# Will this change to a Trainium2 kernel pass its check?

The kernel runs 3 model parts in a row (qwen306, citri, f5) on the 8 cores of one Trainium2 chip. It is written with Tile and Bass and kept as a source tree under src/, which a build step joins into one file. The check builds it, runs it in the instruction-level simulator with the race detector on, and compares the outputs with a reference. The source before the change passes.

## The change

~~~diff
--- a/src/qwen306/attn.py
+++ b/src/qwen306/attn.py
@@ -14,11 +14,13 @@
     top = stat[:, N_MAX + h : N_MAX + h + 1]
     softmax.row_max(nc, top, ps[:, :end])
     nc.vector.tensor_scalar(k.sb("q.diag", j % 2)[:, h, :], k.consts.ident[:], top, None, ALU.mult)
+def next_bank(k):
+    k.turn_st += 1
+    return B_ST[k.turn_st % len(B_ST)]
 def weigh(k, j, g):
     nc, qkt, pt = k.nc, k.sb("q.qkt"), k.sb("q.pt", j % 2)
     n = min(2, j + 1 - g)
-    ps = k.bank(B_ST[(k.turn_st) % len(B_ST)], [P, n, HEADS, P], F32, "st")
-    k.turn_st += 1
+    ps = k.bank(next_bank(k), [P, n, HEADS, P], F32, "st")
     for i in range(n):
         key = g + i
         nc.tensor.matmul(ps[:, i], lhsT=qkt[:, 2, key * P : (key + 1) * P], rhs=qkt[:, 0:2, j * P : (j + 1) * P], start=True, stop=False)
--- a/src/qwen306/boot.py
+++ b/src/qwen306/boot.py
@@ -12,11 +12,12 @@
     for n, _, _ in WEIGHTS:
         w = k.sb(f"q.w{n}")
         burst(k, f"w{n}", [(w, w[:], k.ins[f"qwen306_w_{n}"][:, :].rearrange("(p k) c -> p k c", k=KT))])
+def load_gains(k):
+    rows = k.sb("q.rows")
+    burst(k, "gains", [(rows, rows[:, at : at + size], k.ins[f"qwen306_{n}"][:].unsqueeze(0)) for n, at, size in GAINS], k.nc.scalar)
 def load_tables(k):
-    raw, rows = k.sb("q.raw"), k.sb("q.rows")
-    moves = [(rows, rows[:, at : at + size], k.ins[f"qwen306_{n}"][:].unsqueeze(0)) for n, at, size in GAINS]
-    moves += [(raw, raw[:, i, :, :], k.ins[f"qwen306_{n}"][:, :].rearrange("(p r) c -> p r c", p=P)) for i, n in enumerate(("cos", "sin"))]
-    burst(k, "tables", moves)
+    raw = k.sb("q.raw")
+    burst(k, "tables", [(raw, raw[:, i, :, :], k.ins[f"qwen306_{n}"][:, :].rearrange("(p r) c -> p r c", p=P)) for i, n in enumerate(("cos", "sin"))])
 def load_own(k, pid):
     nc, x, own = k.nc, k.ins["qwen306_x"], k.sb("q.own")
     nc.sync.dma_start(own[:LEN_B, :], x[bass.ds(pid * LEN_B + FIRST_B, LEN_B), :])
--- a/src/qwen306/pipeline.py
+++ b/src/qwen306/pipeline.py
@@ -2,49 +2,53 @@
 from src.common.types import ENG
 from src.qwen306 import attn, boot, proj, qkv
 from src.qwen306.config import B_EARLY, B_GRAM, B_QKV, B_TURN, B_XT, HEADS, TILES
-AHEAD = 4
+AHEAD = 3
 def prologue(k):
     warm.hold(k, B_TURN, 6)
+    qkv.turn_x(k, 0, B_XT[0])
+    qkv.row_scale(k, 0, B_GRAM)
+    warm.hold(k, B_TURN, 8)
+    boot.spread_gains(k)
+    boot.fold_gain(k)
+    qkv.scale_rows(k, 0, qkv.project(k, 0, B_EARLY[0]))
+    qkv.turn_x(k, 1, B_XT[1])
+    qkv.row_scale(k, 1, B_GRAM)
+    boot.turn_rows(k)
+    ps = qkv.project(k, 1, B_EARLY[2])
+    boot.turn_columns(k)
+    qkv.scale_rows(k, 1, ps)
+    qkv.turn_x(k, 2, B_XT[2])
+    qkv.row_scale(k, 2, B_GRAM)
+    qkv.turn_x(k, 3, B_XT[0])
+    qkv.scale_rows(k, 2, qkv.project(k, 2, B_EARLY[0]))
+    qkv.row_scale(k, 3, B_GRAM)
+    qkv.turn_x(k, 4, B_XT[1])
     for j in range(2):
-        qkv.turn_x(k, j, B_XT[j])
-        qkv.row_scale(k, j, B_GRAM)
-    boot.spread_gains(k)
-    boot.turn_rows(k)
-    boot.fold_gain(k)
-    for j in range(AHEAD):
-        ps = qkv.project(k, j, B_EARLY[0])
-        if j == 0:
-            boot.turn_columns(k)
-        qkv.scale_rows(k, j, ps)
-        qkv.turn_x(k, j + 2, B_XT[j % 3])
-        if j + 2 <= AHEAD:
-            qkv.row_scale(k, j + 2, B_GRAM)
-        if j >= 2:
-            qkv.rope(k, j - 2)
-            qkv.turn_qk(k, j - 2)
+        qkv.rope(k, j)
+        qkv.turn_qk(k, j)
     for h in range(HEADS):
         attn.scores(k, 0, h)
 def step(k, j):
-    ahead = j + 1 < TILES
-    if ahead:
+    groups = list(range(0, j + 1, 2))
+    if j + 1 < TILES:
         attn.scores(k, j + 1, 0)
-    if j + 2 < TILES:
-        qkv.rope(k, j + 2)
-    groups = list(range(0, j + 1, 2))
     for g in groups[:2]:
         attn.weigh(k, j, g)
-    if ahead:
+    if j + 1 < TILES:
         attn.scores(k, j + 1, 1)
     for g in groups[2:]:
         attn.weigh(k, j, g)
+    if j:
+        attn.turn_mix(k, j - 1)
+    ps = qkv.project(k, j + AHEAD, B_QKV) if j + AHEAD < TILES else None
     if j + 2 < TILES:
+        qkv.rope(k, j + 2)
         qkv.turn_qk(k, j + 2)
+    if ps:
+        qkv.scale_rows(k, j + AHEAD, ps)
     attn.mix(k, j)
-    if j + AHEAD < TILES:
-        qkv.scale_rows(k, j + AHEAD, qkv.project(k, j + AHEAD, B_QKV))
-    attn.turn_mix(k, j)
     if j + AHEAD + 1 < TILES:
-        qkv.row_scale(k, j + AHEAD + 1, B_QKV)
+        qkv.row_scale(k, j + AHEAD + 1, attn.next_bank(k))
     if j + AHEAD + 2 < TILES:
         qkv.turn_x(k, j + AHEAD + 2, B_TURN)
 def run(k):
@@ -55,7 +59,7 @@
     with k.tc.manual_schedule(engines={ENG.PE, ENG.Activation, ENG.DVE}):
         for j in range(TILES):
             step(k, j)
-            if j == 2:
+            if j == 3:
                 proj.send_early(k, x)
     proj.send_late(k, x)
     warm.hold(k, B_QKV, 14)
--- a/src/schedule.py
+++ b/src/schedule.py
@@ -62,10 +62,11 @@
     with k.tc.manual_schedule(engines={ENG.SP, ENG.Pool, ENG.DVE}):
         warm.start(k)
         k.consts = consts.Consts(k)
+        q_boot.load_gains(k)
         q_boot.load_x(k, range(1))
+        q_boot.load_weights(k)
+        q_boot.load_x(k, range(1, 2))
         q_boot.load_tables(k)
-        q_boot.load_x(k, range(1, 2))
-        q_boot.load_weights(k)
         q_boot.load_x(k, range(2, q_config.TILES))
         for j in range(q_config.TILES):
             k.nc.gpsimd.memset(k.sb("q.qkv", j)[:, 512:513], 1.0)
~~~

## Review

The change reorders the attention pipeline, lowers AHEAD from 4 to 3 and splits the boot loads. What do the old prologue, step and run functions in src/qwen306/pipeline.py contain in full?

~~~text
$ cat -n src/qwen306/pipeline.py | sed -n '1,70p'
1	from src.common import warm
2	from src.common.types import ENG
3	from src.qwen306 import attn, boot, proj, qkv
4	from src.qwen306.config import B_EARLY, B_GRAM, B_QKV, B_TURN, B_XT, HEADS, TILES
5	AHEAD = 4
6	def prologue(k):
7	    warm.hold(k, B_TURN, 6)
8	    for j in range(2):
9	        qkv.turn_x(k, j, B_XT[j])
10	        qkv.row_scale(k, j, B_GRAM)
11	    boot.spread_gains(k)
12	    boot.turn_rows(k)
13	    boot.fold_gain(k)
14	    for j in range(AHEAD):
15	        ps = qkv.project(k, j, B_EARLY[0])
16	        if j == 0:
17	            boot.turn_columns(k)
18	        qkv.scale_rows(k, j, ps)
19	        qkv.turn_x(k, j + 2, B_XT[j % 3])
20	        if j + 2 <= AHEAD:
21	            qkv.row_scale(k, j + 2, B_GRAM)
22	        if j >= 2:
23	            qkv.rope(k, j - 2)
24	            qkv.turn_qk(k, j - 2)
25	    for h in range(HEADS):
26	        attn.scores(k, 0, h)
27	def step(k, j):
28	    ahead = j + 1 < TILES
29	    if ahead:
30	        attn.scores(k, j + 1, 0)
31	    if j + 2 < TILES:
32	        qkv.rope(k, j + 2)
33	    groups = list(range(0, j + 1, 2))
34	    for g in groups[:2]:
35	        attn.weigh(k, j, g)
36	    if ahead:
37	        attn.scores(k, j + 1, 1)
38	    for g in groups[2:]:
39	        attn.weigh(k, j, g)
40	    if j + 2 < TILES:
41	        qkv.turn_qk(k, j + 2)
42	    attn.mix(k, j)
43	    if j + AHEAD < TILES:
44	        qkv.scale_rows(k, j + AHEAD, qkv.project(k, j + AHEAD, B_QKV))
45	    attn.turn_mix(k, j)
46	    if j + AHEAD + 1 < TILES:
47	        qkv.row_scale(k, j + AHEAD + 1, B_QKV)
48	    if j + AHEAD + 2 < TILES:
49	        qkv.turn_x(k, j + AHEAD + 2, B_TURN)
50	def run(k):
51	    k.turn_st = 0
52	    with k.tc.manual_schedule(engines={ENG.PE, ENG.Activation, ENG.DVE, ENG.Pool}):
53	        prologue(k)
54	    x = proj.open_exchange(k)
55	    with k.tc.manual_schedule(engines={ENG.PE, ENG.Activation, ENG.DVE}):
56	        for j in range(TILES):
57	            step(k, j)
58	            if j == 2:
59	                proj.send_early(k, x)
60	    proj.send_late(k, x)
61	    warm.hold(k, B_QKV, 14)
62	    x.close()
~~~

The old prologue turns x tiles 0 to 5 and scales rows 0 to 4, and the old step calls turn_mix(j) at line 45, before row_scale and turn_x. The new step calls turn_mix(j - 1), and the shown loop gives no call for the last tile. What do scores, weigh, mix and turn_mix read and write?

~~~text
$ cat -n src/qwen306/attn.py | sed -n '1,80p'
1	from src.common import softmax
2	from src.common.types import ACT, ALU, F32, P
3	from src.qwen306.config import B_PV, B_S, B_ST, B_TURN, HEAD, HEADS
4	N_MAX, N_INV = 8, 10
5	def scores(k, j, h):
6	    nc, qkt, stat, end = k.nc, k.sb("q.qkt"), k.sb("q.stat", j), (j + 1) * P
7	    one = end <= 512
8	    ps = k.bank(B_S + h if one else B_S, [P, 512 if one else 1024], F32, "s")
9	    query = qkt[:, h, j * P : end]
10	    for c in range(0, end, 512):
11	        e = min(end, c + 512)
12	        nc.tensor.matmul(ps[:, c:e], lhsT=query, rhs=qkt[:, 2, c:e], start=True, stop=e < end)
13	    nc.tensor.matmul(ps[:, j * P : end], lhsT=k.consts.ident[:], rhs=k.consts.causal[:], start=False, stop=True)
14	    top = stat[:, N_MAX + h : N_MAX + h + 1]
15	    softmax.row_max(nc, top, ps[:, :end])
16	    nc.vector.tensor_scalar(k.sb("q.diag", j % 2)[:, h, :], k.consts.ident[:], top, None, ALU.mult)
17	def weigh(k, j, g):
18	    nc, qkt, pt = k.nc, k.sb("q.qkt"), k.sb("q.pt", j % 2)
19	    n = min(2, j + 1 - g)
20	    ps = k.bank(B_ST[(k.turn_st) % len(B_ST)], [P, n, HEADS, P], F32, "st")
21	    k.turn_st += 1
22	    for i in range(n):
23	        key = g + i
24	        nc.tensor.matmul(ps[:, i], lhsT=qkt[:, 2, key * P : (key + 1) * P], rhs=qkt[:, 0:2, j * P : (j + 1) * P], start=True, stop=False)
25	        if key == j:
26	            nc.tensor.matmul(ps[:, i], lhsT=k.consts.ident[:], rhs=k.consts.causal_t[:], start=False, stop=False)
27	        nc.tensor.matmul(ps[:, i], lhsT=k.consts.ones[:], rhs=k.sb("q.diag", j % 2)[:], start=False, stop=True)
28	    nc.scalar.activation(pt[:, g : g + n], ps[:], ACT.Exp)
29	def mix(k, j):
30	    nc, pt, stat, out = k.nc, k.sb("q.pt", j % 2), k.sb("q.stat", j), k.sb("q.mixrow", j % 2)
31	    ps = k.bank(B_PV, [P, HEADS, HEAD + 1], F32, "pv")
32	    for h in range(HEADS):
33	        for i in range(j + 1):
34	            nc.tensor.matmul(ps[:, h, :], lhsT=pt[:, i, h, :], rhs=k.sb("q.qkv", i)[:, 384:513], start=i == 0, stop=i == j)
35	    inv = stat[:, N_INV : N_INV + HEADS]
36	    nc.vector.reciprocal(inv, ps[:, :, HEAD])
37	    for h in range(HEADS):
38	        nc.scalar.activation(out[:, h, :], ps[:, h, :HEAD], ACT.Copy, scale=inv[:, h : h + 1])
39	def turn_mix(k, j):
40	    nc, row = k.nc, k.sb("q.mixrow", j % 2)
41	    ps = k.bank(B_TURN, [P, HEADS, P], k.sb("q.mixrow").dtype, "mixt")
42	    for h in range(HEADS):
43	        nc.tensor.transpose(ps[:, h, :], row[:, h, :], k.consts.ident[:])
44	    nc.vector.tensor_copy(k.sb("q.mix")[:, :, j * P : (j + 1) * P], ps[:])
~~~

The last tile stays open: the old step calls turn_mix(j), the new one turn_mix(j - 1). Do send_early or send_late in src/qwen306/proj.py turn the last mix, and which tiles do they send?

~~~text
$ cat -n src/qwen306/proj.py | sed -n '1,80p'
1	from src.common.exchange import Exchange
2	from src.common.matmul import accumulate, flip
3	from src.common.norms import inv_sqrt, mean_square
4	from src.common.types import ALU, F32, P
5	from src.qwen306.config import B_H2, B_PROJ, EPS, FIRST_B, KT, LEN_B, WIDTH
6	WORD = "R p h (S t) -> S p (R h) t"
7	def open_exchange(k):
8	    every = k.sb("q.mixall")
9	    return Exchange(k, "mix", [every[:, :, LEN_B:], every[:, :, :LEN_B]])
10	def send_early(k, x):
11	    x.send(k.sb("q.mix")[:, :, :FIRST_B], scatter=WORD)
12	def send_late(k, x):
13	    x.send(k.sb("q.mix")[:, :, FIRST_B:], scatter=WORD)
14	def project(k):
15	    nc, every, x1 = k.nc, k.sb("q.mixall"), k.sb("q.x1")
16	    ps = k.bank(B_PROJ, [P, WIDTH], F32, "wo")
17	    for n in range(2):
18	        col = slice(512 * n, 512 * n + 512)
19	        accumulate(nc, ps[:, col], [(every[:, c, :], k.stream.take(f"q.wo{c // 4}")[:, c % 4, col]) for c in range(16)])
20	        nc.vector.tensor_tensor(x1[:, col], ps[:, col], k.sb("q.own")[:, col], ALU.add)
21	    for i in range(4):
22	        k.stream.done(f"q.wo{i}")
23	def norm(k):
24	    nc, x1, h2, stat = k.nc, k.sb("q.x1"), k.sb("q.h2"), k.sb("q.stat2")
25	    mean_square(nc, stat[:, 0:1], x1[:], WIDTH, k.sb("q.waste")[:])
26	    inv_sqrt(k, stat[:, 1:2], stat[:, 0:1], EPS)
27	    nc.vector.tensor_scalar(h2[:], x1[:], stat[:, 1:2], None, ALU.mult)
28	    ps = flip(k, B_H2, [h2[:, i * P : (i + 1) * P] for i in range(KT)], P, "h2t")
29	    for i in range(KT):
30	        nc.vector.tensor_scalar(k.sb("q.h2t")[:, i, :], ps[:, i, :], k.vec.col("qwen306_g_m", i), None, ALU.mult)
~~~

src/qwen306/proj.py holds no turn of the mix: send_late at line 13 reads q.mix from FIRST_B on, and send_early reads up to FIRST_B. What are TILES, FIRST_B, LEN_B and the bank numbers?

~~~text
$ cat -n src/qwen306/config.py | sed -n '1,80p'
1	NAME = "qwen306"
2	TOKENS, WIDTH, HIDDEN = 1024, 1024, 3072
3	HEADS, HEAD = 2, 128
4	TILES, KT = TOKENS // 128, WIDTH // 128
5	FIRST_B, LEN_B, LEN_A = 384, 80, 48
6	SCALE, EPS = 0.088388348, 1e-6
7	COLS = ("core_a", "core_b", "hbm")
8	SHARDS = {"qwen306_w_q": (None, COLS), "qwen306_w_k": (None, COLS), "qwen306_w_v": (None, COLS)}
9	B_S, B_ST, B_PV, B_QKV, B_TURN = 0, (2, 3, 4), 5, 6, 7
10	B_XT, B_EARLY, B_GRAM = (2, 3, 4), (6, 0, 1), 5
11	B_PROJ, B_H2, B_GATE, B_UP, B_HID, B_DOWN = 6, 4, (0, 2), (1, 3), (4, 5), 6
12	VECTORS = [("qwen306_g_m", 8)]
~~~

The lines of src/qwen306/proj.py left open whether another file turns the last mix tile. Which lines of src name turn_mix, turn_st, q.mix, q.mixrow, send_early, send_late or AHEAD?

~~~text
$ grep -rnE 'turn_mix|turn_st|q\.mix|send_early|send_late|AHEAD|mixrow' src
src/qwen306/proj.py:8:    every = k.sb("q.mixall")
src/qwen306/proj.py:10:def send_early(k, x):
src/qwen306/proj.py:11:    x.send(k.sb("q.mix")[:, :, :FIRST_B], scatter=WORD)
src/qwen306/proj.py:12:def send_late(k, x):
src/qwen306/proj.py:13:    x.send(k.sb("q.mix")[:, :, FIRST_B:], scatter=WORD)
src/qwen306/proj.py:15:    nc, every, x1 = k.nc, k.sb("q.mixall"), k.sb("q.x1")
src/qwen306/attn.py:20:    ps = k.bank(B_ST[(k.turn_st) % len(B_ST)], [P, n, HEADS, P], F32, "st")
src/qwen306/attn.py:21:    k.turn_st += 1
src/qwen306/attn.py:30:    nc, pt, stat, out = k.nc, k.sb("q.pt", j % 2), k.sb("q.stat", j), k.sb("q.mixrow", j % 2)
src/qwen306/attn.py:39:def turn_mix(k, j):
src/qwen306/attn.py:40:    nc, row = k.nc, k.sb("q.mixrow", j % 2)
src/qwen306/attn.py:41:    ps = k.bank(B_TURN, [P, HEADS, P], k.sb("q.mixrow").dtype, "mixt")
src/qwen306/attn.py:44:    nc.vector.tensor_copy(k.sb("q.mix")[:, :, j * P : (j + 1) * P], ps[:])
src/qwen306/plan.py:25:    p.add("q.mixrow", [P, HEADS, HEAD], BF16, b, z, copies=2)
src/qwen306/plan.py:26:    p.add("q.mix", [P, HEADS, TOKENS], BF16, b, z)
src/qwen306/plan.py:27:    p.add("q.mixall", [P, 16, P], BF16, b, "q_proj")
src/qwen306/pipeline.py:5:AHEAD = 4
src/qwen306/pipeline.py:14:    for j in range(AHEAD):
src/qwen306/pipeline.py:20:        if j + 2 <= AHEAD:
src/qwen306/pipeline.py:43:    if j + AHEAD < TILES:
src/qwen306/pipeline.py:44:        qkv.scale_rows(k, j + AHEAD, qkv.project(k, j + AHEAD, B_QKV))
src/qwen306/pipeline.py:45:    attn.turn_mix(k, j)
src/qwen306/pipeline.py:46:    if j + AHEAD + 1 < TILES:
src/qwen306/pipeline.py:47:        qkv.row_scale(k, j + AHEAD + 1, B_QKV)
src/qwen306/pipeline.py:48:    if j + AHEAD + 2 < TILES:
src/qwen306/pipeline.py:49:        qkv.turn_x(k, j + AHEAD + 2, B_TURN)
src/qwen306/pipeline.py:51:    k.turn_st = 0
src/qwen306/pipeline.py:59:                proj.send_early(k, x)
src/qwen306/pipeline.py:60:    proj.send_late(k, x)
src/f5/attn.py:37:    nc, pt, v, inv, row, out = k.nc, k.sb("f.pt"), k.sb("f.v"), k.sb("f.inv"), k.sb("f.mixrow"), k.sb("f.mix")
src/f5/plan.py:29:    p.add("f.mixrow", [P, TILES, P], BF16, "f_attn")
~~~

config.py gives TILES 1024 // 128 = 8 and FIRST_B 384, and the grep names attn.py line 44 as the writer of q.mix, with one caller in pipeline.py. The new prologue uses qkv functions in a new order, and the new step gives row_scale a bank of B_ST. What do turn_x, row_scale, project, scale_rows, rope and turn_qk read and write?

~~~text
$ cat -n src/qwen306/qkv.py | sed -n '1,80p'
1	from src.common.matmul import accumulate, flip
2	from src.common.norms import inv_sqrt, mean_square
3	from src.common.types import ACT, ALU, F32, P
4	from src.qwen306.config import B_TURN, EPS, HEAD, KT, WIDTH
5	S_MS, S_R, H_MS, H_R = 0, 1, 2, 5
6	def row_scale(k, j, bank):
7	    nc, stat, xt = k.nc, k.sb("q.stat", j), k.sb("q.xt", j)
8	    ps = k.bank(bank, [P, P], F32, "gram")
9	    accumulate(nc, ps[:], [(xt[:, i, :], xt[:, i, :]) for i in range(KT)])
10	    square = stat[:, S_MS : S_MS + 1]
11	    nc.vector.scalar_tensor_tensor(k.sb("q.waste")[:, :P], ps[:], 1.0 / WIDTH, k.consts.ident[:], ALU.mult, ALU.mult, accum_out=square)
12	    inv_sqrt(k, stat[:, S_R : S_R + 1], square, EPS)
13	def turn_x(k, j, bank):
14	    x = k.sb("q.x", j)[:].rearrange("t (p i) -> t i p", i=KT)
15	    ps = flip(k, bank, [x[:, i, :] for i in range(KT)], P, "xt")
16	    k.nc.vector.tensor_copy(k.sb("q.xt", j)[:], ps[:])
17	def project(k, j, bank):
18	    xt, w = k.sb("q.xt", j), k.sb("q.wqkv")
19	    ps = k.bank(bank, [P, 512], F32, "qkv")
20	    accumulate(k.nc, ps[:], [(xt[:, i, :], w[:, i, :]) for i in range(KT)])
21	    return ps
22	def scale_rows(k, j, ps):
23	    stat, qkv = k.sb("q.stat", j), k.sb("q.qkv", j)
24	    k.nc.scalar.activation(qkv[:, :512], ps[:], ACT.Copy, scale=stat[:, S_R : S_R + 1])
25	    for h in range(3):
26	        mean_square(k.nc, stat[:, H_MS + h : H_MS + h + 1], qkv[:, h * HEAD : (h + 1) * HEAD], HEAD, k.sb("q.waste")[:, :HEAD])
27	    inv_sqrt(k, stat[:, H_R : H_R + 3], stat[:, H_MS : H_MS + 3], EPS)
28	def rope(k, j):
29	    nc, stat, qkv, gain, trig = k.nc, k.sb("q.stat", j), k.sb("q.qkv", j), k.sb("q.gain"), k.sb("q.trig")
30	    work, out = k.sb("q.rope", j % 2), k.sb("q.roped", j % 2)
31	    for h in range(3):
32	        part = slice(h * HEAD, (h + 1) * HEAD)
33	        nc.vector.scalar_tensor_tensor(work[:, 0, part], qkv[:, part], stat[:, H_R + h : H_R + h + 1], gain[:, h, :], ALU.mult, ALU.mult)
34	    halves = lambda ap: ap.rearrange("p (h s c) -> p h s c", h=3, s=2)
35	    src, straight, cross, turned = (halves(ap) for ap in (work[:, 0, :], work[:, 1, :], work[:, 2, :], out[:]))
36	    cos, sin = (trig[:, j, i, :].unsqueeze(1).to_broadcast([P, 3, 64]) for i in range(2))
37	    for s, op in ((0, ALU.subtract), (1, ALU.add)):
38	        nc.vector.tensor_tensor(straight[:, :, s, :], src[:, :, s, :], cos, ALU.mult)
39	        nc.vector.tensor_tensor(cross[:, :, s, :], src[:, :, 1 - s, :], sin, ALU.mult)
40	        nc.vector.tensor_tensor(turned[:, :, s, :], straight[:, :, s, :], cross[:, :, s, :], op)
41	def turn_qk(k, j):
42	    out = k.sb("q.roped", j % 2)
43	    ps = flip(k, B_TURN, [out[:, h * HEAD : (h + 1) * HEAD] for h in range(3)], P, "qkt")
44	    k.nc.scalar.activation(k.sb("q.qkt")[:, :, j * P : (j + 1) * P], ps[:], ACT.Copy)
~~~

The pipeline sends q.mix through an Exchange, and send_late at line 13 of proj.py reads the last columns. How does Exchange.send read its source?

~~~text
$ cat -n src/common/exchange.py | sed -n '1,80p'
1	from concourse.libnrt import ArmIdentity, get_dma_mask_from_physical, logical_to_physical_core_id
2	from src.common.types import CORES, ENG
3	ALL = [list(range(CORES))]
4	NODE = 128
5	class Exchange:
6	    def __init__(self, k, name, outs):
7	        self.k, self.name, self.outs = k, name, outs
8	        self.flow = k.tc.collective(replica_groups=ALL, shared_outs=outs, sems=len(outs))
9	        self.handle = self.flow.__enter__()
10	        self.due, self.sent = {}, 0
11	    def send(self, in_, gather=None, scatter=None):
12	        i, self.sent = self.sent, self.sent + 1
13	        word = {"repeat": gather} if gather else {"rearrange": scatter}
14	        self.due[i] = self.handle.remote_dma_broadcast_einops(self.outs[i], in_, remote_sem=self.handle.sems[i], **word)
15	    def deliver(self, moves):
16	        i, self.sent = self.sent, self.sent + 1
17	        sem, out = self.handle.sems[i], self.outs[i]
18	        for arm in self.k.tc.SwitchCoreId([ENG.Pool], n=NODE):
19	            me, first = arm.logical % CORES, arm.logical - arm.logical % CORES
20	            place = [int(logical_to_physical_core_id(first + r)) for r in range(CORES)]
21	            if not moves[me]:
22	                self.handle.wait_entry_barrier(synchronizes=[out])
23	            for rank, dst, src in moves[me]:
24	                at, wires = ArmIdentity(place[rank], n=NODE).pa, get_dma_mask_from_physical(int(arm), place[rank])
25	                self.handle.remote_dma(dst, src, remote_sem=sem, pid=at.pnc, routing_id=at.rid, dma_engine_mask=wires)
26	            due = sum(get_dma_mask_from_physical(place[r], int(arm)).bit_count() for r in range(CORES) for m in moves[r] if m[0] == me)
27	            if due:
28	                self.handle.wait_inc(sem, due, acquire=[out])
29	    def receive(self, i, hold=False):
30	        self.handle.wait_inc(self.handle.sems[i], self.due.pop(i), acquire=[self.outs[i]], block_collective=hold)
31	    def close(self):
32	        for i in sorted(self.due):
33	            self.receive(i)
34	        self.flow.__exit__(None, None, None)
~~~

The last tile of q.mix may be read without a write. Which lines in lib report a read of unwritten or replaced memory, at build or in the simulator?

~~~text
$ grep -rnE 'uninit|unwritten|never written|before (any )?write|not written|poison|without a writer' lib/concourse
(library or docs, not printed)
~~~

The grep pointed to timeline_sim.py line 176, a switch for uninitialized reads, and to bass_interp.py for memory filled with 0xFF. Which lines of lib/concourse name uninitialized reads?

~~~text
$ grep -rnE '[Uu]ninitiali[sz]ed' lib/concourse
(library or docs, not printed)
~~~

The grep pointed to bass_interp_rust.pyi line 453 for the switch of uninitialized reads. Does that stub say at which granularity a stale tensor counts as unwritten?

~~~text
$ cat -n lib/concourse/bass_interp_rust.pyi | sed -n '440,500p'
(library or docs, not printed)
~~~

The stub at lines 461 to 465 says that with the switch on, its default, a read raises if it meets bytes that nothing wrote or that belong to another tensor; turning the switch off is meant for runs that do not test data values. The unwritten last columns of q.mix weigh most. Does the check stop at the read by send_late?

## Verdict

1. The change sets AHEAD to 3, reorders the prologue, moves the row_scale of the step to a B_ST bank, loads the gains on nc.scalar, sends early after j == 3, and replaces turn_mix(k, j) by turn_mix(k, j - 1) under "if j".
2. Tile inputs: the new prologue turns x 0 to 4 and scales and projects 0 to 2; it also scales row 3. Step j projects j + 3, scales row j + 4 and turns x j + 5, so each follows its producer. rope(j + 2) follows scale_rows(j + 2). This point is closed.
3. Early send: q.mix columns below FIRST_B = 384 are tiles 0 to 2. turn_mix(2) now stands in step 3, before the send. This point is closed.
4. Last tile: TILES = 8, so the last turn in the loop is turn_mix(6). The grep over src shows attn.py line 44 as the writer of q.mix and one caller, in pipeline.py; the change adds none after the loop. Columns 896 to 1023 stay unwritten, yet send_late (proj.py line 13) reads columns 384 to 1023.
5. Before, pipeline.py line 45 wrote them. By bass_interp_rust.pyi lines 461 to 465, a read of bytes that nothing wrote raises while the switch is on, as it is by default. This weighs most: bad read.

Forecast: bad read.

## The check

~~~text
tile_stack_qwen306_citri_f5.py: 41 modules, 1386 lines
E   concourse.bass_interp.WorkerFailure: Worker process crashed during simulation: 3 (exit code 1), 4 (exit code 1), 7 (exit code 1), 8 (exit code 1)
E   Worker 3 raised RuntimeError: Attempt to read data for sbuf tensor q_mix_0_104_671 (id: 76) accessed memory that's partially uninitialized [len(self.mem_ids) = 205]
E   caused by RuntimeError: in instruction I-1155: OpDebugInfo(OpDebugInfoData { op_name: None, tensorizer_id: None, filename: Some("tile_stack_qwen306_citri_f5.py"), lineno: Some(233), bass_funcname: Some("common_exchange__Exchange.send"), kernel_name: Some("test_tile_stack_qwen306_citri_f5:timed_kernel"), 
E   (The other workers' errors are in this exception's `raised`, and on stderr.)
1 failed
~~~

## Finding the cause

The run stopped with a RuntimeError on q_mix_0_104_671 as partially uninitialized, in Exchange.send. Which exact lines of the changed run function surround the loop and the sends?

~~~text
$ cat -n src/qwen306/pipeline.py | sed -n '30,66p'
30	        attn.scores(k, 0, h)
31	def step(k, j):
32	    groups = list(range(0, j + 1, 2))
33	    if j + 1 < TILES:
34	        attn.scores(k, j + 1, 0)
35	    for g in groups[:2]:
36	        attn.weigh(k, j, g)
37	    if j + 1 < TILES:
38	        attn.scores(k, j + 1, 1)
39	    for g in groups[2:]:
40	        attn.weigh(k, j, g)
41	    if j:
42	        attn.turn_mix(k, j - 1)
43	    ps = qkv.project(k, j + AHEAD, B_QKV) if j + AHEAD < TILES else None
44	    if j + 2 < TILES:
45	        qkv.rope(k, j + 2)
46	        qkv.turn_qk(k, j + 2)
47	    if ps:
48	        qkv.scale_rows(k, j + AHEAD, ps)
49	    attn.mix(k, j)
50	    if j + AHEAD + 1 < TILES:
51	        qkv.row_scale(k, j + AHEAD + 1, attn.next_bank(k))
52	    if j + AHEAD + 2 < TILES:
53	        qkv.turn_x(k, j + AHEAD + 2, B_TURN)
54	def run(k):
55	    k.turn_st = 0
56	    with k.tc.manual_schedule(engines={ENG.PE, ENG.Activation, ENG.DVE, ENG.Pool}):
57	        prologue(k)
58	    x = proj.open_exchange(k)
59	    with k.tc.manual_schedule(engines={ENG.PE, ENG.Activation, ENG.DVE}):
60	        for j in range(TILES):
61	            step(k, j)
62	            if j == 3:
63	                proj.send_early(k, x)
64	    proj.send_late(k, x)
65	    warm.hold(k, B_QKV, 14)
66	    x.close()
~~~

Lines 41 and 42 of the changed pipeline.py turn tile j - 1 in step j, and lines 59 to 64 hold no turn between the loop and send_late. Does one turn of tile TILES - 1 after the loop, still in the manual schedule, let the check pass?

The message names q_mix_0_104_671, the tile q.mix, and Exchange.send as its reader, with part of the read uninitialized. The change replaced attn.turn_mix(k, j), which stood in step before row_scale and turn_x, by attn.turn_mix(k, j - 1) under "if j" (src/qwen306/pipeline.py lines 41 and 42). The loop at lines 60 and 61 runs j from 0 to 7, since TILES is 1024 // 128 = 8, so tiles 0 to 6 are turned. Line 44 of attn.py writes columns j * 128 to (j + 1) * 128 of q.mix, so columns 896 to 1023 get no write. After the loop, send_late (proj.py line 13) sends the columns from FIRST_B = 384 to 1023. mix(7) had filled q.mixrow, but nothing carried that row into q.mix.

~~~diff
--- a/src/qwen306/pipeline.py
+++ b/src/qwen306/pipeline.py
@@ -61,6 +61,7 @@
             step(k, j)
             if j == 3:
                 proj.send_early(k, x)
+        attn.turn_mix(k, TILES - 1)
     proj.send_late(k, x)
     warm.hold(k, B_QKV, 14)
     x.close()
~~~

With the last turn added after the loop, q.mix is fully written before send_late reads it, and the check likely passes. The bank order and the gains burst on nc.scalar remain points that were not closed by reading.

~~~text
tile_stack_qwen306_citri_f5.py: 41 modules, 1387 lines
Relative error of output 0 in the simulator: 3.323e-03
Relative error of output 1 in the simulator: 3.894e-03
Relative error of output 2 in the simulator: 4.718e-03
1 passed
~~~

## Why

In src/qwen306/pipeline.py the change replaced attn.turn_mix(k, j) by attn.turn_mix(k, j - 1) under "if j". With TILES = 8 the loop ends at j = 7, so only tiles 0 to 6 are turned, and columns 896 to 1023 of q.mix get no write. send_late in proj.py sends columns 384 to 1023. The first run raised "partially uninitialized" on q_mix_0_104_671 in Exchange.send. Adding only attn.turn_mix(k, TILES - 1) after the loop, with the rest of the change kept, gave "1 passed", which isolates the missing turn. In these runs the check failed where send_late read q.mix with tile 7 unturned; it passed where all eight tiles were turned before send_late, in the source before the change and in the patched version alike.

Read before the verdict: src/qwen306/pipeline.py:1-70, src/qwen306/attn.py:1-80, src/qwen306/proj.py:1-80, src/qwen306/config.py:1-80, src/qwen306/qkv.py:1-80, src/common/exchange.py:1-80, lib/concourse/bass_interp_rust.pyi:440-500.
